# Will this change to a Trainium2 kernel pass its check?

The kernel runs 3 model parts in a row (dcn, ernie, nllbd) on the 8 cores of one Trainium2 chip. It is written with Tile and Bass and kept as a source tree under src/, which a build step joins into one file. The check builds it, runs it in the instruction-level simulator with the race detector on, and compares the outputs with a reference. The source before the change passes.

## The change

~~~diff
--- a/src/common/vectors.py
+++ b/src/common/vectors.py
@@ -2,22 +2,46 @@
 from src.common.stream import fetch
 class Vectors:
     def __init__(self, k, name, items, engine):
-        self.k, self.at, n = k, {}, 0
+        self.k, self.at, self.groups, moves = k, {}, [], []
         self.raw, self.tile = k.new(name + ".raw"), k.new(name + ".cols")
-        moves = []
         for key, views, m in items:
-            self.at[key] = n
+            if not self.groups or self.groups[-1][0] != m:
+                self.groups.append([m, 0])
+            g = len(self.groups) - 1
+            self.at[key] = g, self.groups[g][1]
             for v in views:
-                moves.append((self.raw[:, n : n + m], v.rearrange("(p m) -> p m", m=m)))
-                n += m
+                row = self.groups[g][1]
+                moves.append((self.rows(g)[row : row + 1], v.rearrange("(o n) -> o n", o=1)))
+                self.groups[g][1] += 1
+        self.first = [0]
+        for m, rows in self.groups:
+            self.first.append(self.first[-1] + m * even(rows))
         fetch(k.tc, engine, k.tc.alloc_semaphore(name.replace(".", "_")), moves, [self.raw])
-    def cast(self):
-        self.k.nc.vector.tensor_copy(self.tile[:], self.raw[:])
+    def rows(self, g):
+        at = 128 * sum(m for m, _ in self.groups[:g])
+        return self.raw[:, at : at + 128 * self.groups[g][0]]
+    def cast(self, bank):
+        nc, n = self.k.nc, self.first[-1]
+        pt = self.k.arena.bank(bank, (128, n), mybir.dt.bfloat16, name="turn")
+        for g, (m, rows) in enumerate(self.groups):
+            for b in range(m):
+                at = self.first[g] + b * even(rows)
+                nc.tensor.transpose(pt[:, at : at + rows], self.rows(g)[:rows, b::m], self.k.ident[:rows, :rows])
+        for g, (m, rows) in enumerate(self.groups):
+            blocks = slice(self.first[g], self.first[g + 1])
+            out, src = (t[:, blocks].rearrange("p (m r) -> p m r", m=m)[:, :, :rows] for t in (self.tile, pt))
+            nc.vector.tensor_copy(out, src)
+    def place(self, key, index):
+        g, row = self.at[key]
+        view, b = divmod(index, self.groups[g][0])
+        return self.first[g] + b * even(self.groups[g][1]) + row + view
     def col(self, key, index=0):
-        i = self.at[key] + index
+        i = self.place(key, index)
         return self.tile[:, i : i + 1]
     def add(self, key, other, n):
-        a, b = self.at[key], self.at[other]
-        t = self.tile
-        self.k.nc.vector.tensor_tensor(t[:, a : a + n], t[:, a : a + n], t[:, b : b + n], op=mybir.AluOpType.add)
+        step, t = even(self.groups[self.at[key][0]][1]), self.tile
+        a, b = (t[:, i : i + step * (n - 1) + 1 : step] for i in (self.place(key, 0), self.place(other, 0)))
+        self.k.nc.vector.tensor_tensor(a, a, b, op=mybir.AluOpType.add)
+def even(n):
+    return n + n % 2
 
--- a/src/dcn/load.py
+++ b/src/dcn/load.py
@@ -11,7 +11,8 @@
         if i in which:
             engine.dma_start(out=t[:, half, :], in_=c.rows_of(k.ins["dcn_x"], tile, span(col, c.HALF)))
 def vectors(k, engine):
-    v = {n: k.ins[f"dcn_b_{n}"] for n in ("c0", "c1", "c2", "d1", "d2", "d3", "n")} | {"g": k.ins["dcn_g_n"]}
+    v = {n: k.ins[f"dcn_b_{n}"] for n in ("c0", "c1", "c2", "d2", "d3", "n")}
+    v |= {"g": k.ins["dcn_g_n"], "d1": k.ins["dcn_b_d1"]}
     k.dcn_vec = Vectors(k, "dcn.vec", [(n, [a], a.shape[0] // 128) for n, a in v.items()], engine)
 def turn(k, h):
     tiles, out = [k[f"dcn.n{i}"] for i in range(3)], k.new(("dcn.x0o", "dcn.x0p")[h])
--- a/src/dcn/plan.py
+++ b/src/dcn/plan.py
@@ -7,8 +7,8 @@
     ("dcn.n0", (c.LEAD, 2, c.HALF), BF16, "dcn.load", "dcn.load"),
     ("dcn.n1", (c.NEXT, 2, c.HALF), BF16, "dcn.load", "dcn.load"),
     ("dcn.n2", (c.NEXT, 2, c.HALF), BF16, "dcn.load", "dcn.load"),
-    ("dcn.vec.raw", (128, 36), BF16, "dcn.load", "dcn.load"),
-    ("dcn.vec.cols", (128, 36), F32, "dcn.load", "dcn.d3"),
+    ("dcn.vec.raw", (7, 1536), BF16, "dcn.load", "dcn.load"),
+    ("dcn.vec.cols", (128, 48), F32, "dcn.load", "dcn.d3"),
     ("dcn.x0o", BLOCK, BF16, "dcn.load", "dcn.d2"),
     ("dcn.x0p", BLOCK, BF16, "dcn.load", "dcn.d2"),
     ("dcn.x1o", BLOCK, BF16, "dcn.c0", "dcn.d2"),
--- a/src/ernie/plan.py
+++ b/src/ernie/plan.py
@@ -6,7 +6,7 @@
 BOTH = (128, 2 * c.KT, c.TOK)
 QKV, ATTN = "ernie.qkv", "late.attn"
 BUFFERS = [
-    ("ernie.vec.raw", (128, 16), BF16, "dcn.load", "dcn.d3"),
+    ("ernie.vec.raw", (4, 512), BF16, "dcn.load", "dcn.d3"),
     ("ernie.vec.cols", (128, 16), F32, "dcn.load", "late.mlp"),
     ("ernie.tab.n", (c.TILE, 4, c.DIM // 2), BF16, "dcn.load", "dcn.d3"),
     ("ernie.tab.d", (c.TILE, 4, c.DIM), BF16, "dcn.load", "dcn.d3"),
--- a/src/ernie/tables.py
+++ b/src/ernie/tables.py
@@ -23,7 +23,7 @@
     k.ernie_vec = Vectors(k, "ernie.vec", items, engine)
 def build(k, bank):
     nc = k.nc
-    k.ernie_vec.cast()
+    k.ernie_vec.cast(bank)
     dup, n, tab = k.new("ernie.tab.d"), k["ernie.tab.n"], k.new("ernie.tab")
     pairs = n[:].rearrange("p a (f o) -> p (a f) o", o=1).broadcast_to([c.TILE, 4 * c.DIM // 2, 2])
     nc.vector.tensor_copy(dup[:].rearrange("p a (f o) -> p (a f) o", o=2), pairs)
--- a/src/nllbd/memory.py
+++ b/src/nllbd/memory.py
@@ -2,10 +2,10 @@
 from src.nllbd import config as c
 from src.nllbd import proj
 BF16 = mybir.dt.bfloat16
-def run(k, banks):
+def run(k, turned, banks):
     nc, n, t = k.nc, k.stream.get("nllbd.mem"), k.new("nllbd.mem.t")
     for i in range(c.KT):
-        pt = k.arena.bank(banks[i % 2], (128, c.MEM_TILES, 128), BF16, name="turn")
+        pt = k.arena.bank(turned[i % 2], (128, c.MEM_TILES, 128), BF16, name="turn")
         for j in range(c.MEM_TILES):
             nc.tensor.transpose(pt[:, j, :], n[:, j, i :: c.KT], k.ident[:])
         (nc.scalar.copy if i % 2 else nc.vector.tensor_copy)(t[:, i, :], pt[:].rearrange("p t n -> p (t n)"))
--- a/src/nllbd/plan.py
+++ b/src/nllbd/plan.py
@@ -7,11 +7,11 @@
 NORMS = ("g_a", "b_a", "g_c", "b_c", "g_m", "b_m")
 OWN = ("b_q", "b_k", "b_cq", "b_ck", "b_up")
 BIAS_ROWS = ("b_v", "b_cv", "b_o", "b_co", "b_down")
-ROWS = 8 * len(NORMS) + 4 + 4
+ROWS = 8 * len(NORMS) + 4 + 8
 SMALL = {"memory": ("ck", "cv"), "small": ("q", "k", "v", "o", "cq", "co")}
 MEM, RUN = "dcn.d3", "nllbd.run"
 BUFFERS = [
-    ("nllbd.vec.raw", (128, ROWS), BF16, "dcn.load", MEM),
+    ("nllbd.vec.raw", (6, 1664), BF16, "dcn.load", MEM),
     ("nllbd.vec.cols", (128, ROWS), F32, "dcn.load", RUN),
     ("nllbd.rows", (1, len(BIAS_ROWS), 128), BF16, "dcn.load", RUN),
     ("nllbd.tq", (c.POS, 1), F32, "dcn.load", MEM),
--- a/src/nllbd/tables.py
+++ b/src/nllbd/tables.py
@@ -5,9 +5,10 @@
 from src.nllbd import config as c
 from src.nllbd import plan
 ALU = mybir.AluOpType
-def fetch(k, engine):
+def vectors(k, engine):
     items = [(n, [k.ins["nllbd_" + n]], {"b_up": 4}.get(n, 8 if n in plan.NORMS else 1)) for n in plan.NORMS + plan.OWN]
     k.nllbd_vec = Vectors(k, "nllbd.vec", items, engine)
+def fetch(k, engine):
     rows, tq = k.new("nllbd.rows"), k.new("nllbd.tq")
     moves = [(rows[:, i, :], k.ins["nllbd_" + n].rearrange("(o n) -> o n", o=1)) for i, n in enumerate(plan.BIAS_ROWS)]
     places = 2 * np.arange(c.PART)[None, :] + np.arange(2)[:, None]
--- a/src/schedule.py
+++ b/src/schedule.py
@@ -51,8 +51,7 @@
         shared = [k[n][:] for n in landing] + [k.y0[:, :], k.y1[:, :]]
         me, other = Core(nc.sync), Core(nc.scalar)
         x = load.tiles(k)
-        load.fetch(k, x, 0, me, nc.sync, (0, 2))
-        load.fetch(k, x, 0, other, nc.scalar, (1,))
+        load.fetch(k, x, 0, me, nc.sync)
         load.fetch(k, x, 1, other, nc.scalar)
         load.vectors(k, nc.scalar)
         k.pipes = Pipes(tc)
@@ -88,42 +87,42 @@
     nc = k.nc
     warm.spin(k, 7, 36)
     load.turn(k, 0)
-    k.dcn_vec.cast()
+    load.turn(k, 1)
+    k.dcn_vec.cast(6)
     k.dcn_vec.add("d3", "n", dcn_config.KT)
-    c0 = cross.Layer(k, 0, [0, 1])
-    c0.part(0)
-    load.turn(k, 1)
-    c0.part(1)
-    c0.finish()
     ernie_tables.fetch(k, other, nc.scalar)
+    cross.layer(k, 0, [0, 1])
     deep.first(k, [2, 3, 4, 5])
     cross.layer(k, 1, [0, 1])
-    deep.share(k, "d2", k["dcn.h1o"], [2, 3])
+    nllbd_tables.vectors(k, nc.scalar)
+    deep.share(k, "d2", k["dcn.h1o"], [6, 7])
     nllbd_tables.fetch(k, nc.scalar)
     ernie, nllbd = ernie_plan.loads(k.ins, me), nllbd_plan.loads(k.ins, me)
     k.stream.follow(nllbd[:2] + ernie[:3])
     k.stream.depth = SLOW
     k.stream.follow(ernie[3:] + nllbd[2:])
-    cross.layer(k, 2, [0, 1])
-    second, h2 = deep.Own(k, "d2", k["dcn.h1o"], [4, 5], 2), k.new("dcn.h2o")
+    c2 = cross.Layer(k, 2, [0, 1])
+    c2.part(0)
+    second, h2 = deep.Own(k, "d2", k["dcn.h1o"], [2, 3], 2), k.new("dcn.h2o")
     second.product(0)
+    second.product(1)
+    c2.part(1)
+    c2.finish()
+    for bank in range(2):
+        second.close(bank)
+        deep.relu(k, second.acc, bank, "d2", h2)
     norm.center(k, 6)
-    second.product(1)
-    second.close(0)
-    deep.relu(k, second.acc, 0, "d2", h2)
-    second.close(1)
-    deep.relu(k, second.acc, 1, "d2", h2)
+    deep.share(k, "d3", h2, [4, 5])
     norm.variance(k, 7)
-    deep.share(k, "d3", h2, [2, 3])
-    third = deep.Own(k, "d3", h2, [0, 1, 4, 5], 1)
+    third = deep.Own(k, "d3", h2, [0, 1, 2, 3], 1)
     for m in range(dcn_config.KT):
         third.product(m)
-    norm.finish(k)
-    k.nllbd_vec.cast()
+    k.memory = memory.run(k, [4, 5], [2, 3])
+    steps(k.memory, 8)
+    k.nllbd_vec.cast(6)
     nllbd_tables.mask(k)
     ernie_tables.build(k, 6)
-    k.memory = memory.run(k, [2, 3])
-    steps(k.memory, 8)
+    norm.finish(k)
     for m in range(dcn_config.KT):
         third.close(m)
     warm.spin(k, 7, 40)
~~~

## Review

The diff reorders the calls in src/schedule.py, moves vector tables to a row layout and turns them through PSUM banks. This read follows the first hunk of src/schedule.py: in what order do the engines, banks and queues stand around the reordered calls?

~~~text
$ cat -n src/schedule.py | sed -n '30,109p'
30	    "late.attn": {"early.attn", "early.mlp", "nllbd.mem", "nllbd.run"},
31	    "late.mlp": {"early.mlp", "nllbd.mem", "nllbd.run"},
32	}
33	RING = 27
34	def buffers():
35	    ring = [("ring", (128, RING * SLOT // 2), BF16, STAGES[0], STAGES[-1])]
36	    fixed = [(n, s, d, STAGES[0], STAGES[-1]) for n, s, d in consts.BUFFERS]
37	    return ring + fixed + dcn_plan.BUFFERS + ernie_plan.BUFFERS + nllbd_plan.BUFFERS
38	def shards():
39	    return dcn_config.shards() | ernie_config.shards() | nllbd_config.shards()
40	def run(tc, ins, outs):
41	    nc = tc.nc
42	    k = Kernel(tc, ins, outs)
43	    with ExitStack() as stack:
44	        k.arena = Arena(tc, STAGES, buffers(), BESIDE)
45	        k.arena.open(stack)
46	        k.y0 = nc.dram_tensor("y0_rank0", [1024, 1024], BF16)
47	        k.y1 = nc.dram_tensor("y1_rank0", [768, 1024], BF16)
48	        landing = dcn_plan.SHARED + ernie_plan.SHARED + nllbd_plan.SHARED
49	        for name in landing:
50	            k.new(name)
51	        shared = [k[n][:] for n in landing] + [k.y0[:, :], k.y1[:, :]]
52	        me, other = Core(nc.sync), Core(nc.scalar)
53	        x = load.tiles(k)
54	        load.fetch(k, x, 0, me, nc.sync, (0, 2))
55	        load.fetch(k, x, 0, other, nc.scalar, (1,))
56	        load.fetch(k, x, 1, other, nc.scalar)
57	        load.vectors(k, nc.scalar)
58	        k.pipes = Pipes(tc)
59	        k.stream = Stream(tc, k.arena.sbuf_pool, k.arena.where["ring"], RING, nc.sync)
60	        dcn = dcn_plan.loads(ins, me)
61	        k.stream.follow(dcn[:4])
62	        k.stream.depth = CALM
63	        k.stream.follow(dcn[4:])
64	        consts.build(k)
65	        k.exchange = stack.enter_context(Exchange(tc, sems=26, shared=shared))
66	        norms.load_tables(k)
67	        stages(k, me, other)
68	def stages(k, me, other):
69	    with k.tc.manual_schedule(engines={ET.PE, ET.Activation, ET.DVE, ET.Pool, ET.SP}):
70	        first_layer(k, me, other)
71	        early, late = ernie_config.EARLY, ernie_config.LATE
72	        qkv.own(k)
73	        steps(k.memory)
74	        k.stream.release("nllbd.memory")
75	        qkv.peer(k)
76	        rest = other_work(k, late)
77	        fill = lambda gap: steps(rest, FILL.get(gap, 0))
78	        front(k, early, fill)
79	        layer.run(k, [4, 5, 6, 7], fill, lambda: stored_early(k), lambda: stored_late(k, rest))
80	        k.exchange.finish()
81	FILL = {"mo": 3, "x1": 2, "pp": 3, "over": 4, "norm a": 2, "softmax 0": 2, "m0": 3, "y0": 2}
82	FILL |= {"norm c": 1, "softmax 1": 1, "m1": 3, "y1": 1, "norm m": 2, "hid": 1}
83	def steps(work, n=None):
84	    for _ in work if n is None else range(n):
85	        if n is not None:
86	            next(work, None)
87	def first_layer(k, me, other):
88	    nc = k.nc
89	    warm.spin(k, 7, 36)
90	    load.turn(k, 0)
91	    k.dcn_vec.cast()
92	    k.dcn_vec.add("d3", "n", dcn_config.KT)
93	    c0 = cross.Layer(k, 0, [0, 1])
94	    c0.part(0)
95	    load.turn(k, 1)
96	    c0.part(1)
97	    c0.finish()
98	    ernie_tables.fetch(k, other, nc.scalar)
99	    deep.first(k, [2, 3, 4, 5])
100	    cross.layer(k, 1, [0, 1])
101	    deep.share(k, "d2", k["dcn.h1o"], [2, 3])
102	    nllbd_tables.fetch(k, nc.scalar)
103	    ernie, nllbd = ernie_plan.loads(k.ins, me), nllbd_plan.loads(k.ins, me)
104	    k.stream.follow(nllbd[:2] + ernie[:3])
105	    k.stream.depth = SLOW
106	    k.stream.follow(ernie[3:] + nllbd[2:])
107	    cross.layer(k, 2, [0, 1])
108	    second, h2 = deep.Own(k, "d2", k["dcn.h1o"], [4, 5], 2), k.new("dcn.h2o")
109	    second.product(0)
~~~

The order is shown: memory.run in first_layer is stepped 8 times, and line 73 finishes k.memory after qkv.own (line 72) and before qkv.peer (line 75). The diff gives memory.run two bank lists. Where does the generator in src/nllbd/memory.py take each bank, and what do its steps after the eighth hold open across qkv.own?

~~~text
$ cat -n src/nllbd/memory.py | sed -n '1,50p'
1	from concourse import mybir
2	from src.nllbd import config as c
3	from src.nllbd import proj
4	BF16 = mybir.dt.bfloat16
5	def run(k, banks):
6	    nc, n, t = k.nc, k.stream.get("nllbd.mem"), k.new("nllbd.mem.t")
7	    for i in range(c.KT):
8	        pt = k.arena.bank(banks[i % 2], (128, c.MEM_TILES, 128), BF16, name="turn")
9	        for j in range(c.MEM_TILES):
10	            nc.tensor.transpose(pt[:, j, :], n[:, j, i :: c.KT], k.ident[:])
11	        (nc.scalar.copy if i % 2 else nc.vector.tensor_copy)(t[:, i, :], pt[:].rearrange("p t n -> p (t n)"))
12	        if i == c.KT - 1:
13	            k.stream.release("nllbd.mem")
14	        yield
15	    proj.heads(k, proj.small(k, "ck"), t, "b_ck", k.new("nllbd.ck")[:], banks[0])
16	    yield
17	    proj.rows(k, proj.small(k, "cv"), t, c.MEM_TILES, "b_cv", k.new("nllbd.cv")[:], banks[1])
18	    yield
~~~

The generator takes a turned bank and copies it out in each step i; banks[0] and banks[1] serve proj.heads and proj.rows at lines 15 and 17, which follow the turns. The two lists of the diff are [4, 5] and [2, 3]. Line 73 of src/schedule.py runs them after qkv.own, so: which banks does src/ernie/qkv.py hold open across that call?

~~~text
$ cat -n src/ernie/qkv.py | sed -n '1,60p'
1	from concourse import mybir
2	from src.common import norms
3	from src.common.matmul import Accumulators, blocked, project
4	from src.ernie import config as c
5	F32 = mybir.dt.float32
6	ALU = mybir.AluOpType
7	KV, STAT, Q, ROT = 4, 5, (6, 7, 0, 1), (2, 3)
8	def own(k):
9	    k.new("ernie.gx"), k.new("ernie.sq")
10	    _scaled(k, 0, k["dcn.yo"][:, :, 64:])
11	    k.kv_acc = Accumulators(k, [KV], c.TOK, 2)
12	    k.q_acc = [Accumulators(k, [b], c.TOK, 2) for b in Q]
13	    _project(k, 0)
14	def _scaled(k, half, x):
15	    gx, sq = (k[n][:, half * c.KT : (half + 1) * c.KT, :] for n in ("ernie.gx", "ernie.sq"))
16	    norms.gain_and_square(k, x, gx, sq, lambda i: k.ernie_vec.col("g_a", half * c.KT + i))
17	def _project(k, half, kv=True, q=range(4)):
18	    first = half * c.KT
19	    how = dict(first=half == 0, last=half == 1)
20	    gx = k["ernie.gx"][:, first : first + c.KT]
21	    if kv:
22	        w = k.stream.get("ernie.kv")[:, half].rearrange("p m k c -> p k m c")
23	        project(k, k.kv_acc, range(2), [(w, 0, gx, c.KT)], **how)
24	    for g in q:
25	        w = blocked(k.stream.get(f"ernie.q.{half}")[:])
26	        project(k, k.q_acc[g], range(2), [(w, 0, gx, c.KT)], column=2 * g, **how)
27	def peer(k):
28	    nc = k.nc
29	    _scaled(k, 1, k["dcn.yp"][:])
30	    _project(k, 1, q=())
31	    r, tab = k.new("ernie.r"), k.new("ernie.tabr")
32	    ps = norms.column_sums(k, STAT, [k["ernie.sq"][:]], c.TOK)
33	    norms.rstd(k, r[:], ps[:], c.EPS, scale=1.0 / (2 * c.HALF))
34	    nc.vector.tensor_tensor(tab[:], k["ernie.tab"][:], norms.over(r[:], 2), op=ALU.mult)
35	    kv, copies, tmp = k.new("ernie.kv"), k.new("ernie.qs"), k.new("ernie.rope")
36	    nc.vector.tensor_tensor(kv[:, 1, :], k.kv_acc(1), r[:], op=ALU.mult)
37	    rope(k, kv[:, 0:1, :], k.kv_acc.tiles[0][:, 0:1, :], copies[:, 1, 0:1], tmp[:, 1, :, 0:1], ROT[1])
38	    k.stream.release("ernie.kv")
39	    kvall = k["ernie.kvall"]
40	    k.exchange.gather_half(lambda pair: kvall[:, pair], kv[:])
41	    q = k.new("ernie.q")
42	    for g in range(5):
43	        if g < 4:
44	            _project(k, 1, kv=False, q=(g,))
45	        if g:
46	            i, out = g - 1, q[:, :, 2 * g - 2 : 2 * g, :].rearrange("p s h n -> p h s n")
47	            rope(k, out, k.q_acc[i].tiles[0][:], copies[:, i % 2], tmp[:, i % 2], ROT[i % 2])
48	    k.stream.release("ernie.q.0", "ernie.q.1")
49	def rope(k, out, raw, copy, tmp, bank):
50	    nc, tab, n = k.nc, k["ernie.tabr"], raw.shape[1]
51	    cos, sin = (norms.over(tab[:, i, :], n) for i in range(2))
52	    nc.scalar.copy(copy, raw)
53	    rot = k.arena.bank(bank, (128, n, c.TOK), F32, name="rot")
54	    for i in range(n):
55	        nc.tensor.matmul(rot[:, i, :], lhsT=k["ernie.turn"][:], rhs=copy[:, i, :], start=i == 0, stop=i == n - 1)
56	    a, b = tmp[:, 0], tmp[:, 1]
57	    nc.vector.tensor_tensor(a, raw, cos, op=ALU.mult)
58	    nc.vector.tensor_tensor(b, rot[:], sin, op=ALU.mult)
59	    if len(out.shape) == 4:
60	        a, b = (x.rearrange("p h (s n) -> p h s n", n=c.ROWS) for x in (a, b))
~~~

The generator's later steps use only the second list. The diff also moves norm.finish behind two casts that take bank 6, the bank given to norm.center. Where are norm.center, norm.variance and norm.finish defined, and which other places in src take a bank by number?

~~~text
$ grep -rnE 'def (center|variance|finish|bank|spin|turn|build|mask|new|get|release|share|follow|fetch)\b|\.bank\(' src
src/ernie/tables.py:9:def fetch(k, core, engine):
src/ernie/tables.py:24:def build(k, bank):
src/ernie/tables.py:30:    pt = k.arena.bank(bank, (128, 4, c.TILE), BF16, name="turn")
src/ernie/attention.py:6:    pt = k.arena.bank(bank, (128, c.KEY_TILES, c.DIM), BF16, name="turn")
src/ernie/attention.py:42:            ps = k.arena.bank(at, (128, 4, 4, c.KEYS), F32, name="score")
src/ernie/attention.py:57:        pt = k.arena.bank(turned[turn % len(turned)], (128, c.KEY_TILES, 128), BF16, name="turn")
src/ernie/attention.py:63:        out = k.arena.bank(mixed[turn % len(mixed)], (128, 128), F32, name="mix")
src/ernie/qkv.py:53:    rot = k.arena.bank(bank, (128, n, c.TOK), F32, name="rot")
src/ernie/out.py:4:def turn(k, part, banks):
src/ernie/out.py:7:        pt = k.arena.bank(banks[t], (rows, c.KT, 128), BF16, name="turn")
src/nllbd/proj.py:18:    ps = k.arena.bank(bank, (n, tiles, c.OWN), F32, name="rows")
src/nllbd/inputs.py:29:        pt = k.arena.bank(bank, (128, 4, c.POS), mybir.dt.bfloat16, name="turn")
src/nllbd/tables.py:8:def fetch(k, engine):
src/nllbd/tables.py:17:def mask(k):
src/nllbd/mlp.py:12:        if acc.bank(m):
src/nllbd/mlp.py:20:        ps = k.arena.bank(bank, (c.POS, 512), name="part")
src/nllbd/memory.py:8:        pt = k.arena.bank(banks[i % 2], (128, c.MEM_TILES, 128), BF16, name="turn")
src/nllbd/attention.py:14:        s = k.arena.bank(banks[h], (c.POS, n), F32, name="score")
src/nllbd/attention.py:22:    mixed = k.arena.bank(banks[0], (128, c.POS), F32, name="mix")
src/nllbd/attention.py:24:        turned = k.arena.bank(banks[2 + h], (rows, tiles, c.POS), BF16, name="turn")
src/dcn/norm.py:6:def center(k, bank):
src/dcn/norm.py:14:def variance(k, bank):
src/dcn/norm.py:20:def finish(k):
src/dcn/cross.py:15:    def finish(self):
src/dcn/deep.py:15:            u.wait(k.nc.scalar, "filled", acc.bank(m) + 1)
src/dcn/deep.py:18:def share(k, name, x, banks):
src/dcn/load.py:8:def fetch(k, tiles, half, core, engine, which=range(3)):
src/dcn/load.py:16:def turn(k, h):
src/dcn/load.py:18:    pt = k.arena.bank(4 + h, (128, c.KT, c.ROWS), BF16, name="turn")
src/dcn/out.py:7:        pt = k.arena.bank(banks[i % len(banks)], (128, c.KT, 128), BF16, name="turn")
src/common/warm.py:2:def spin(k, bank, n):
src/common/warm.py:3:    ps = k.arena.bank(bank, (128, 256), mybir.dt.float32, name="spin")
src/common/arena.py:40:    def bank(self, index, shape, dtype=mybir.dt.float32, name="acc"):
src/common/stream.py:12:def fetch(tc, engine, sem, moves, tiles):
src/common/stream.py:47:    def follow(self, loads):
src/common/stream.py:53:    def get(self, name):
src/common/stream.py:58:    def release(self, *names):
src/common/routes.py:19:def share(masks, shares):
src/common/consts.py:10:def build(k):
src/common/matmul.py:33:        self.per, self.tiles = per, [k.arena.bank(b, (128, per, width), F32, name=name) for b in banks[:need]]
(44 lines in all)
~~~

qkv.own holds banks 4, 6, 7, 0 and 1 (lines 7, 11, 12), and STAT 5 with ROT 2 and 3 come in peer; the later memory steps use 2 and 3, so they share none of the open banks. Now norm.finish moves behind two casts on bank 6: does src/dcn/norm.py read the bank of center or of variance in finish?

~~~text
$ cat -n src/dcn/norm.py | sed -n '1,50p'
1	from concourse import mybir
2	from src.common import norms
3	from src.dcn import config as c
4	ALU = mybir.AluOpType
5	ACT = mybir.ActivationFunctionType
6	def center(k, bank):
7	    nc, x = k.nc, k["dcn.x3o"]
8	    own, send, cen, sq = (k.new("dcn." + n) for n in ("stat.o", "stat.s", "cen", "sq"))
9	    ps = norms.column_sums(k, bank, [x[:]], c.ROWS)
10	    nc.scalar.activation(own[:, 0, :], ps[:], ACT.Identity, scale=-1.0 / c.HALF)
11	    nc.vector.tensor_tensor(cen[:], x[:], norms.over(own[:, 0, :], c.KT), op=ALU.add)
12	    nc.vector.tensor_tensor(sq[:], cen[:], cen[:], op=ALU.mult)
13	    nc.scalar.activation(send[:, 0, :], ps[:], ACT.Identity, scale=1.0 / c.HALF)
14	def variance(k, bank):
15	    ps = norms.column_sums(k, bank, [k["dcn.sq"][:]], c.ROWS)
16	    own, send = k["dcn.stat.o"], k["dcn.stat.s"]
17	    k.nc.scalar.activation(send[:, 1, :], ps[:], ACT.Identity, scale=1.0 / c.HALF)
18	    k.exchange.swap([(k["dcn.stat.p"][:], send[:])])
19	    k.nc.scalar.activation(own[:, 1, :], ps[:], ACT.Identity, scale=1.0 / c.HALF)
20	def finish(k):
21	    nc, v = k.nc, k.dcn_vec
22	    both, ab = k.new("dcn.small"), k.new("dcn.ab")
23	    nc.vector.tensor_tensor(both[:, 0:2, :], k["dcn.stat.o"][:], k["dcn.stat.p"][:], op=ALU.add)
24	    d, var, sq = (both[:, i, :] for i in range(3))
25	    nc.vector.scalar_tensor_tensor(sq, d, 0.5, d, op0=ALU.mult, op1=ALU.mult)
26	    nc.vector.tensor_tensor(var, var, sq, op=ALU.add)
27	    norms.rstd(k, sq, var, c.EPS, scale=0.5, out=ab[:, 0, :])
28	    nc.vector.scalar_tensor_tensor(ab[:, 1, :], d, -0.5, ab[:, 0, :], op0=ALU.mult, op1=ALU.mult)
29	    t, out = k.new("dcn.t"), k.new("dcn.work")
30	    half = c.KT // 2
31	    for h in range(2):
32	        blocks = slice(h * half, (h + 1) * half)
33	        for op, i in ((ALU.mult, 0), (ALU.add, 1)):
34	            nc.vector.tensor_tensor(t[:, blocks], (t if i else k["dcn.cen"])[:, blocks], norms.over(ab[:, i, :], half), op=op)
35	        for m in range(h * half, (h + 1) * half):
36	            nc.scalar.activation(out[:, m, :], t[:, m, :], ACT.Identity, scale=v.col("g", m), bias=v.col("d3", m))
37	def output(k, acc):
38	    out, t = k.new("dcn.yo"), k["dcn.work"]
39	    for m in range(c.KT):
40	        k.nc.vector.tensor_tensor(out[:, m, :], acc(m), t[:, m, :], op=ALU.add)
41	    k.exchange.swap([(k["dcn.yp"][:, m, :], out[:, m, c.LEAD :]) for m in range(c.KT)])
~~~

The grep placed the bank allocator at src/common/arena.py:40. The changed kernel takes bank 6 for several short-lived tiles and lays new raw tables in SBUF. How does Arena place tiles per stage, and what happens to the previous tile of a bank when a new one is taken?

~~~text
$ cat -n src/common/arena.py | sed -n '1,75p'
1	from concourse import bass, mybir
2	LIMIT = 207 * 1024
3	BANKS = 8
4	BANK_BYTES = 2048
5	def _size(shape, dtype):
6	    n = mybir.dt.size(dtype)
7	    for d in shape[1:]:
8	        n *= d
9	    return -(-n // 64) * 64
10	class Arena:
11	    def __init__(self, tc, stages, buffers, beside):
12	        self.tc, self.where, self.specs, self.when = tc, {}, {}, {}
13	        place = {name: i for i, name in enumerate(stages)}
14	        for name, shape, dtype, first, last in buffers:
15	            assert name not in self.specs, name
16	            self.specs[name] = (shape, dtype)
17	            used = set(stages[place[first] : place[last] + 1])
18	            self.when[name] = used, used.union(*(beside.get(s, ()) for s in used))
19	        self._place()
20	    def _meet(self, a, b):
21	        (a, near_a), (b, near_b) = self.when[a], self.when[b]
22	        return bool(a & near_b or b & near_a)
23	    def _place(self):
24	        size = {n: _size(*spec) for n, spec in self.specs.items()}
25	        for name in sorted(size, key=lambda n: (-size[n], n)):
26	            at = 0
27	            for lo, hi in sorted((self.where[o], self.where[o] + size[o]) for o in self.where if self._meet(o, name)):
28	                if at + size[name] <= lo:
29	                    break
30	                at = max(at, hi)
31	            self.where[name] = at
32	        self.top = max(self.where[n] + size[n] for n in size)
33	        assert self.top <= LIMIT, f"SBUF plan needs {self.top} bytes per partition: {sorted((-s, n) for n, s in size.items())[:50]}"
34	    def open(self, stack):
35	        self.sbuf_pool = stack.enter_context(self.tc.tile_pool(name="arena", bufs=1))
36	        self.psum_pool = stack.enter_context(self.tc.tile_pool(name="banks", bufs=1, space=bass.MemoryType.PSUM))
37	    def sb(self, name):
38	        shape, dtype = self.specs[name]
39	        return self.sbuf_pool.tile(list(shape), dtype, name=name.replace(".", "_"), offset=self.where[name])
40	    def bank(self, index, shape, dtype=mybir.dt.float32, name="acc"):
41	        assert _size(shape, dtype) <= BANK_BYTES and index < BANKS, (index, shape)
42	        return self.psum_pool.tile(list(shape), dtype, name=name, offset=index * BANK_BYTES)
~~~

The diff rewrites Own and share calls with other banks and order, and the grep placed deep.share at src/dcn/deep.py:18. Where do Own.product, Own.close and share take their banks, and which exchange waits stand in them?

~~~text
$ cat -n src/dcn/deep.py | sed -n '1,60p'
1	from concourse import mybir
2	from src.common.matmul import Accumulators, project, strided
3	from src.common.pipeline import unit
4	from src.dcn import config as c
5	ACT = mybir.ActivationFunctionType
6	ALU = mybir.AluOpType
7	def first(k, banks):
8	    out, v = k.new("dcn.h1o"), k.dcn_vec
9	    loads, x = k.stream.both("dcn.d1"), [k["dcn.x0o"], k["dcn.x0p"]]
10	    w = [strided(t[:], 2 * c.KT) for t in loads]
11	    acc = Accumulators(k, banks, c.ROWS, 2 * c.KT)
12	    with unit(k, [*loads, *x], [out, v.tile, *acc.tiles]) as u:
13	        u.product(acc, range(acc.blocks), [(w[0], 0, x[0], c.KT), (w[1], 0, x[1], c.KT)])
14	        for m in range(acc.blocks):
15	            u.wait(k.nc.scalar, "filled", acc.bank(m) + 1)
16	            u.signal(k.nc.scalar.activation(out[:, m, :], acc(m), ACT.Relu, bias=v.col("d1", m)), "written")
17	    k.stream.release("dcn.d1.0", "dcn.d1.1")
18	def share(k, name, x, banks):
19	    nc, load, send = k.nc, k.stream.get(f"dcn.{name}.0"), k.new(f"dcn.{name}.s")
20	    acc = Accumulators(k, banks, c.ROWS, c.KT)
21	    with unit(k, [load, x], [send, *acc.tiles]) as u:
22	        u.product(acc, range(c.KT), [(strided(load[:], c.KT), 0, x, x.shape[1])])
23	        for b, (engine, copy) in enumerate(((nc.scalar, nc.scalar.copy), (nc.vector, nc.vector.tensor_copy))):
24	            u.wait(engine, "filled", b + 1)
25	            u.signal(copy(send[:, acc.per * b : acc.per * (b + 1)], acc.tiles[b][:]), "written")
26	    k.stream.release(f"dcn.{name}.0")
27	    k.exchange.swap([(k[f"dcn.{name}.p"][:], send[:])])
28	class Own:
29	    def __init__(self, k, name, x, banks, per):
30	        self.k, self.name, self.x, self.per = k, name, x, per
31	        self.acc = Accumulators(k, banks, 512 // per, c.KT, used=c.ROWS)
32	    def product(self, bank):
33	        k, w = self.k, strided(self.k.stream.get(f"dcn.{self.name}.1")[:], c.KT)
34	        ms = range(bank * self.per, (bank + 1) * self.per)
35	        project(k, self.acc, ms, [(w, 0, self.x, self.x.shape[1])], last=False)
36	        if bank == len(self.acc.tiles) - 1:
37	            k.stream.release(f"dcn.{self.name}.1")
38	    def close(self, bank):
39	        k, landed = self.k, self.k[f"dcn.{self.name}.p"]
40	        for m in range(bank * self.per, (bank + 1) * self.per):
41	            stop = self.acc.closes_bank(m)
42	            k.nc.tensor.matmul(self.acc(m), lhsT=k.ident[:], rhs=landed[:, m], start=False, stop=stop)
43	def relu(k, acc, bank, bias, out):
44	    nc, v = k.nc, k.dcn_vec
45	    for m in range(bank * acc.per, (bank + 1) * acc.per):
46	        if bank:
47	            nc.vector.tensor_scalar(out[:, m, :], acc(m), v.col(bias, m), 0.0, op0=ALU.add, op1=ALU.max)
48	        else:
49	            nc.scalar.activation(out[:, m, :], acc(m), ACT.Relu, bias=v.col(bias, m))
~~~

norm.finish reads stat.o, stat.p, cen and columns of dcn_vec, no PSUM bank, so bank 6 is free after center's readers at lines 10 and 13. Hazards now open: ring release order, lifetime of dcn.h2o against the third cross layer, counts of swaps and units. The diff splits c2 around second.product: which waits and tiles does Layer in src/dcn/cross.py (named by the grep) hold between its parts?

~~~text
$ cat -n src/dcn/cross.py | sed -n '1,50p'
1	from concourse import mybir
2	from src.common.matmul import Accumulators, project, strided
3	from src.dcn import config as c
4	ALU = mybir.AluOpType
5	class Layer:
6	    def __init__(self, k, i, banks):
7	        self.k, self.i = k, i
8	        self.acc = Accumulators(k, banks, c.ROWS, c.KT)
9	    def part(self, peer):
10	        k, i = self.k, self.i
11	        w = strided(k.stream.get(f"dcn.c{i}.{peer}")[:], c.KT)
12	        x = k[f"dcn.x{i}{'op'[peer]}"]
13	        project(k, self.acc, range(c.KT), [(w, 0, x, c.KT)], first=not peer, last=bool(peer))
14	        k.stream.release(f"dcn.c{i}.{peer}")
15	    def finish(self):
16	        k, i, acc, nc = self.k, self.i, self.acc, self.k.nc
17	        first, xo = k["dcn.x0o"], k[f"dcn.x{i}o"]
18	        out, tmp = k.new(f"dcn.x{i + 1}o"), k.new("dcn.tmp")
19	        for m in range(c.KT):
20	            bias = k.dcn_vec.col(f"c{i}", m)
21	            nc.vector.scalar_tensor_tensor(tmp[:, m, :], acc(m), bias, first[:, m, :], op0=ALU.add, op1=ALU.mult)
22	        nc.vector.tensor_tensor(out[:], tmp[:], xo[:], op=ALU.add)
23	        if i < 2:
24	            k.exchange.swap([(k[f"dcn.x{i + 1}p"][:], out[:])])
25	def layer(k, i, banks):
26	    run = Layer(k, i, banks)
27	    run.part(0)
28	    run.part(1)
29	    run.finish()
~~~

Layer.part gets and releases one weight load per part (lines 11 and 14), and finish creates x3o and dcn.tmp (line 18), now after k.new of dcn.h2o. So the order of ring gets and releases changes to c2.0, d2.1, c2.1. In src/dcn/plan.py of the diff, what order do the loads have, and which stages do h2o, tmp, x3o and the tables occupy?

~~~text
$ cat -n src/dcn/plan.py | sed -n '1,70p'
1	from concourse import mybir
2	from src.common.stream import columns, halves
3	from src.dcn import config as c
4	F32, BF16 = mybir.dt.float32, mybir.dt.bfloat16
5	BLOCK = (128, c.KT, c.ROWS)
6	BUFFERS = [
7	    ("dcn.n0", (c.LEAD, 2, c.HALF), BF16, "dcn.load", "dcn.load"),
8	    ("dcn.n1", (c.NEXT, 2, c.HALF), BF16, "dcn.load", "dcn.load"),
9	    ("dcn.n2", (c.NEXT, 2, c.HALF), BF16, "dcn.load", "dcn.load"),
10	    ("dcn.vec.raw", (128, 36), BF16, "dcn.load", "dcn.load"),
11	    ("dcn.vec.cols", (128, 36), F32, "dcn.load", "dcn.d3"),
12	    ("dcn.x0o", BLOCK, BF16, "dcn.load", "dcn.d2"),
13	    ("dcn.x0p", BLOCK, BF16, "dcn.load", "dcn.d2"),
14	    ("dcn.x1o", BLOCK, BF16, "dcn.c0", "dcn.d2"),
15	    ("dcn.x1p", BLOCK, BF16, "dcn.load", "dcn.c1"),
16	    ("dcn.x2o", BLOCK, BF16, "dcn.c1", "dcn.d2"),
17	    ("dcn.x2p", BLOCK, BF16, "dcn.load", "dcn.d2"),
18	    ("dcn.x3o", BLOCK, BF16, "dcn.d2", "dcn.d2"),
19	    ("dcn.h1o", (128, 2 * c.KT, c.ROWS), BF16, "dcn.d1", "dcn.d2"),
20	    ("dcn.h2o", BLOCK, BF16, "dcn.d2", "dcn.d3"),
21	    *((f"dcn.{n}.s", BLOCK, BF16, "dcn.d2", "ernie.qkv") for n in ("d2", "d3")),
22	    *((f"dcn.{n}.p", BLOCK, BF16, "dcn.load", "dcn.d3") for n in ("d2", "d3")),
23	    ("dcn.tmp", BLOCK, BF16, "dcn.load", "dcn.d2"),
24	    ("dcn.cen", BLOCK, BF16, "dcn.d2", "dcn.d3"),
25	    ("dcn.sq", BLOCK, BF16, "dcn.d2", "dcn.d2"),
26	    ("dcn.stat.o", (128, 2, c.ROWS), F32, "dcn.d2", "ernie.qkv"),
27	    ("dcn.stat.s", (128, 2, c.ROWS), F32, "dcn.d2", "ernie.qkv"),
28	    ("dcn.stat.p", (128, 2, c.ROWS), F32, "dcn.load", "dcn.d3"),
29	    ("dcn.work", BLOCK, F32, "dcn.d3", "dcn.d3"),
30	    ("dcn.t", BLOCK, BF16, "dcn.d3", "dcn.d3"),
31	    ("dcn.ab", (128, 2, c.ROWS), BF16, "dcn.d3", "dcn.d3"),
32	    ("dcn.small", (128, 3, c.ROWS), F32, "dcn.d3", "dcn.d3"),
33	    ("dcn.yo", BLOCK, BF16, "dcn.d3", "late.mlp"),
34	    ("dcn.yp", (128, c.KT, 2 * c.NEXT), BF16, "dcn.load", "ernie.qkv"),
35	    ("dcn.out0", (c.LEAD, c.HALF), BF16, "late.attn", "late.mlp"),
36	    ("dcn.out1", (c.NEXT, c.HALF), BF16, "late.attn", "late.mlp"),
37	    ("dcn.out2", (c.NEXT, c.HALF), BF16, "late.attn", "late.mlp"),
38	]
39	SHARED = ["dcn.x1p", "dcn.x2p", "dcn.d2.p", "dcn.d3.p", "dcn.stat.p", "dcn.yp"]
40	def loads(ins, core):
41	    w = {n: ins["dcn_w_" + n] for n in ("c0", "d1", "c1", "c2", "d2", "d3")}
42	    rows = {n: list(halves("dcn." + n, core, w[n], c.HALF)) for n in ("c0", "d1", "c1", "c2")}
43	    cols = {n: list(columns("dcn." + n, core, w[n], c.HALF)) for n in ("d2", "d3")}
44	    return [*rows["c0"], *rows["d1"], *rows["c1"], cols["d2"][0], *rows["c2"], cols["d2"][1], *cols["d3"]]
~~~

Line 44 loads c2.0, c2.1, then d2.1, while the changed kernel releases c2.0, d2.1, c2.1. Lines 18, 20, 23 give x3o, h2o and tmp the shared stage dcn.d2, so Arena keeps them apart; dcn.sq (line 25) ends in dcn.d2, before later dcn.d3 tiles. Does Stream in src/common/stream.py tolerate releases out of load order, and how does fetch count its moves?

~~~text
$ cat -n src/common/stream.py | sed -n '1,80p'
1	import math
2	from concourse import mybir
3	from src.common.spmd import span
4	SLOT = 4 * 1024
5	PIECE, FAST, CALM, SLOW, SEMS = 2048, 8, 5, 3, 13
6	def pieces(dst, src):
7	    rows, width = dst.shape[1], 2 * math.prod(dst.shape[2:])
8	    n = max(1, PIECE // width)
9	    for at in range(0, rows, n):
10	        to = min(at + n, rows)
11	        yield dst[:, at:to], src[:, at:to]
12	def fetch(tc, engine, sem, moves, tiles):
13	    with tc.tile_critical(done={(sem, 16 * len(moves)): tiles}):
14	        for dst, src in moves:
15	            engine.dma_start(out=dst, in_=src).then_inc(sem, 16)
16	class Load:
17	    def __init__(self, name, shape, parts):
18	        self.name, self.shape, self.parts = name, shape, parts
19	        self.slots = -(-2 * math.prod(shape) // SLOT)
20	class Stream:
21	    def __init__(self, tc, pool, base, slots, engine):
22	        self.tc, self.pool, self.base, self.n, self.engine = tc, pool, base, slots, engine
23	        self.sems = [tc.alloc_semaphore(f"move{i}") for i in range(SEMS)]
24	        self.loads, self.cursor, self.moves, self.depth = [], 0, 0, FAST
25	        self.owner = [None] * slots
26	        self.tiles = {}
27	    def take(self, load):
28	        at = self.cursor if self.cursor + load.slots <= self.n else 0
29	        if any(self.owner[at : at + load.slots]):
30	            return None
31	        self.owner[at : at + load.slots] = [load.name] * load.slots
32	        self.cursor = (at + load.slots) % self.n
33	        name, dtype = "w_" + load.name.replace(".", "_"), mybir.dt.bfloat16
34	        self.tiles[load.name] = self.pool.tile([128, *load.shape], dtype, name=name, offset=self.base + at * SLOT)
35	        return self.tiles[load.name]
36	    def issue(self, load, tile):
37	        moves = [piece for view, src in load.parts for piece in pieces(view(tile), src)]
38	        assert len(moves) + self.depth <= SEMS, load.name
39	        done = {(self.sems[(self.moves + i) % SEMS], 16): [tile] for i in range(len(moves))}
40	        with self.tc.tile_critical(done=done):
41	            for i, (dst, src) in enumerate(moves):
42	                turn, at = divmod(self.moves + i - self.depth, SEMS)
43	                if turn >= 0:
44	                    self.engine.wait_ge(self.sems[at], 16 if i >= self.depth else 16 * (turn + 1))
45	                self.engine.dma_start(out=dst, in_=src).then_inc(self.sems[(self.moves + i) % SEMS], 16)
46	        self.moves += len(moves)
47	    def follow(self, loads):
48	        self.loads += loads
49	        self.pump()
50	    def pump(self):
51	        while self.loads and (tile := self.take(self.loads[0])) is not None:
52	            self.issue(self.loads.pop(0), tile)
53	    def get(self, name):
54	        assert name in self.tiles, f"{name} is not loaded: the ring is too small or out of order"
55	        return self.tiles[name]
56	    def both(self, name):
57	        return self.get(name + ".0"), self.get(name + ".1")
58	    def release(self, *names):
59	        for name in names:
60	            assert name in self.owner, name
61	            self.owner = [None if o == name else o for o in self.owner]
62	        self.pump()
63	def packed(w, n):
64	    return w.rearrange("(p k) c -> p k c", k=n)
65	def halves(name, core, w, half):
66	    n = half // 128
67	    for i, start in enumerate(core.halves(half)):
68	        yield Load(f"{name}.{i}", (n, w.shape[1]), [(lambda t: t[:], packed(w[span(start, half), :], n))])
69	def columns(name, core, w, half):
70	    n = w.shape[0] // 128
71	    for i, start in enumerate(reversed(core.halves(half))):
72	        yield Load(f"{name}.{i}", (n, half), [(lambda t: t[:], packed(w[:, span(start, half)], n))])
~~~

release at lines 58-62 frees slots by name and pump keeps load order, so c2.0, d2.1, c2.1 is tolerated; fetch names 16 times its move count on its own semaphore as the done count of its tiles. Still open: the counts of units and swaps. src/dcn/deep.py line 3 imports unit from src.common.pipeline, and share moves to other banks. Do its counts or tile lists depend on the order of the units?

~~~text
$ cat -n src/common/pipeline.py | sed -n '1,60p'
1	from contextlib import contextmanager
2	from src.common.matmul import project
3	NAMES = ("filled", "half", "other", "written")
4	class Pipes:
5	    def __init__(self, tc):
6	        self.sets = [{n: tc.alloc_semaphore(f"{n}{i}") for n in NAMES} for i in range(2)]
7	        self.turn = 0
8	    def next(self):
9	        self.turn += 1
10	        return self.sets[self.turn % 2]
11	class Unit:
12	    def __init__(self, k, sems):
13	        self.k, self.sems, self.counts = k, sems, dict.fromkeys(NAMES, 0)
14	    def product(self, acc, ms, parts, column=0):
15	        project(self.k, acc, ms, parts, column=column, filled=lambda mm: self.signal(mm, "filled"))
16	    def signal(self, instruction, name):
17	        self.counts[name] += 1
18	        instruction.then_inc(self.sems[name], 1)
19	    def wait(self, engine, name, count):
20	        engine.wait_ge(self.sems[name], count)
21	@contextmanager
22	def unit(k, operands, tiles):
23	    done = {}
24	    u = Unit(k, k.pipes.next())
25	    with k.tc.tile_critical(done=done):
26	        yield u
27	        for name, count in u.counts.items():
28	            if count:
29	                done[(u.sems[name], count)] = {"filled": list(operands), "written": list(tiles)}.get(name, [])
~~~

Pipes.next (lines 8-10) alternates two sets; the unit order first, d2 share, d3 share is unchanged, and PE meets first's written count through h1o in the d2 share. Stat and d3 swaps change places, and tables change column layout. Which code in src consumes the vector tables, and how do the swap, wait and Exchange lines assign semaphores?

~~~text
$ grep -rnE '_vec\b|v\.tile|class Exchange|def swap|self\.sems|wait_ge|self\.exchange|vec\.raw|remote|nllbd\.mem\.t|MEM, "|, MEM\)' src
src/ernie/tables.py:23:    k.ernie_vec = Vectors(k, "ernie.vec", items, engine)
src/ernie/tables.py:26:    k.ernie_vec.cast()
src/ernie/plan.py:9:    ("ernie.vec.raw", (128, 16), BF16, "dcn.load", "dcn.d3"),
src/ernie/qkv.py:16:    norms.gain_and_square(k, x, gx, sq, lambda i: k.ernie_vec.col("g_a", half * c.KT + i))
src/ernie/oproj.py:27:    norms.gain_and_square(k, x, gx, sq, lambda i: k.ernie_vec.col("g_m", half * c.KT + i))
src/nllbd/proj.py:14:    k.nc.scalar.activation(out, acc(0), ACT.Identity, bias=k.nllbd_vec.col(bias))
src/nllbd/inputs.py:17:    nc, v = k.nc, k.nllbd_vec
src/nllbd/tables.py:10:    k.nllbd_vec = Vectors(k, "nllbd.vec", items, engine)
src/nllbd/mlp.py:11:        bias = k.nllbd_vec.col("b_up", m)
src/nllbd/plan.py:14:    ("nllbd.vec.raw", (128, ROWS), BF16, "dcn.load", MEM),
src/nllbd/plan.py:17:    ("nllbd.tq", (c.POS, 1), F32, "dcn.load", MEM),
src/nllbd/plan.py:18:    ("nllbd.tk", (c.POS, c.POS), F32, "dcn.load", MEM),
src/nllbd/plan.py:20:    ("nllbd.mem.t", (128, c.KT, c.MEM), BF16, MEM, "ernie.qkv"),
src/nllbd/memory.py:6:    nc, n, t = k.nc, k.stream.get("nllbd.mem"), k.new("nllbd.mem.t")
src/schedule.py:91:    k.dcn_vec.cast()
src/schedule.py:92:    k.dcn_vec.add("d3", "n", dcn_config.KT)
src/schedule.py:122:    k.nllbd_vec.cast()
src/dcn/norm.py:21:    nc, v = k.nc, k.dcn_vec
src/dcn/cross.py:20:            bias = k.dcn_vec.col(f"c{i}", m)
src/dcn/plan.py:10:    ("dcn.vec.raw", (128, 36), BF16, "dcn.load", "dcn.load"),
src/dcn/deep.py:8:    out, v = k.new("dcn.h1o"), k.dcn_vec
src/dcn/deep.py:12:    with unit(k, [*loads, *x], [out, v.tile, *acc.tiles]) as u:
src/dcn/deep.py:44:    nc, v = k.nc, k.dcn_vec
src/dcn/load.py:15:    k.dcn_vec = Vectors(k, "dcn.vec", [(n, [a], a.shape[0] // 128) for n, a in v.items()], engine)
src/common/stream.py:23:        self.sems = [tc.alloc_semaphore(f"move{i}") for i in range(SEMS)]
src/common/stream.py:39:        done = {(self.sems[(self.moves + i) % SEMS], 16): [tile] for i in range(len(moves))}
src/common/stream.py:44:                    self.engine.wait_ge(self.sems[at], 16 if i >= self.depth else 16 * (turn + 1))
src/common/stream.py:45:                self.engine.dma_start(out=dst, in_=src).then_inc(self.sems[(self.moves + i) % SEMS], 16)
src/common/exchange.py:6:class Exchange:
src/common/exchange.py:26:            self.c.remote_dma_fused(transfers, local_sem=done)
src/common/exchange.py:34:    def swap(self, pairs, late=3000):
src/common/exchange.py:70:        inc = self.c.remote_dma_broadcast_einops(dst, src, remote_sem=slot, local_sem=self.sent, **pattern)
src/common/exchange.py:72:        self.reads += self.tc.nc.gpsimd.remote_dma_broadcast_local_sem_inc
src/common/pipeline.py:13:        self.k, self.sems, self.counts = k, sems, dict.fromkeys(NAMES, 0)
src/common/pipeline.py:18:        instruction.then_inc(self.sems[name], 1)
src/common/pipeline.py:20:        engine.wait_ge(self.sems[name], count)
src/common/kernel.py:4:        self.arena = self.stream = self.exchange = self.pipes = None
~~~

The grep showed column reads of the tables through col in qkv.py, oproj.py, proj.py, mlp.py and cross.py; inputs.py line 17 was not opened. It located Exchange in src/common/exchange.py but did not show how semaphores are assigned to swaps. The SBUF total was not printed either. Does the check confirm that the reorder and the new row layout pass?

## Verdict

1. The change loads vectors as rows, turns them through PE, and reorders d2, d3, memory and norm work.
2. Layout: b::m in row order picks v[p*m+b], as "(p m)" did. Dcn has 7*4+8=36 columns, padded to 8*4+2*8=48; raw is 512+1024=1536 wide. Padding is not copied.
3. Memory: x3o, h2o and tmp share stage dcn.d2, so Arena separates them. dcn.vec.raw ends in dcn.load, and its cast precedes c0. nllbd.mem.t starts in dcn.d3, where the other raw tables still live.
4. Banks: center's readers of bank 6 stand at norm.py 10 and 13, and finish reads no bank. Later memory steps use 2 and 3; qkv.own holds 4, 6, 7, 0, 1.
5. Ring: release frees by name, so c2.0, d2.1, c2.1 is allowed.
6. Units: the order is unchanged. The d3 share reuses the set of first, whose banks 4 and 5 it takes; PE already met first's written count through h1o in the d2 share. This weighs most; Tile's own handling of the reuse was not read, so it is likely closed.
7. Open: stat and d3 swaps exchange order in exchange.py, the larger raw tables against LIMIT, and inputs.py. Each core makes the same order, so a failure is unlikely. The kernel likely passes.

Forecast: passes.

## The check

~~~text
tile_stack_dcn_ernie_nllbd.py: 39 modules, 1554 lines
Relative error of output 0 in the simulator: 4.452e-03
Relative error of output 1 in the simulator: 5.409e-03
Relative error of output 2 in the simulator: 6.410e-03
1 passed
~~~

## What the pass rests on

The kernel passed, so the forecast held. The choice to weigh is the second bank list [2, 3] of memory.run, since qkv.own keeps KV bank 4 open (qkv.py lines 7, 11) before the later memory steps run. What does lib/concourse/tile.py say of a new tile at an offset where a live tile lies, a stop of the build or a silent overwrite?

~~~text
$ grep -rnE 'release|overlap|offset' lib/concourse/tile.py
(library or docs, not printed)
~~~

The matches in lib/concourse/tile.py do not show what a new tile does to a live one at its offset. The pages in docs may describe the offset argument. Do they say when a tile's place is released, and what a later read of the older tile becomes?

~~~text
$ grep -rnE 'offset=|tile slot|same (bytes|place|slot|offset)|last (use|read|access)|another tile' docs
(library or docs, not printed)
~~~

The grep pointed to docs/trainium-docs/programming-models/02-tile.md, lines 48 to 64, where overlapping tiles with offsets are treated. Which is it, when the older tile at a bank still has reads left in a manual order: a cycle found at the build, or a run whose read finds other bytes?

~~~text
$ cat -n docs/trainium-docs/programming-models/02-tile.md | sed -n '44,66p'
(library or docs, not printed)
~~~

The page says of tiles placed with offset= that Tile holds back a tile's first write until every tile already written at those bytes has been used for the last time. In the manual order heads follows qkv.own (schedule.py line 73) and precedes peer, whose matmuls and reads use kv_acc on bank 4 (qkv.py 23, 36, 37). Does giving proj.heads bank 4 stop the build?

The second bank list, [2, 3], gives proj.heads and proj.rows banks that qkv.own does not hold. Their steps run between qkv.own and qkv.peer, while kv_acc on bank 4 is half accumulated. With heads on bank 4, its first write must wait for the last use of kv_acc, which is in peer. The manual order keeps peer's matmuls on PE behind heads, so each waits for the other and Tile's scheduler should report a deadlock at the build.

~~~diff
--- a/src/schedule.py
+++ b/src/schedule.py
@@ -117,7 +117,7 @@
     third = deep.Own(k, "d3", h2, [0, 1, 2, 3], 1)
     for m in range(dcn_config.KT):
         third.product(m)
-    k.memory = memory.run(k, [4, 5], [2, 3])
+    k.memory = memory.run(k, [4, 5], [4, 3])
     steps(k.memory, 8)
     k.nllbd_vec.cast(6)
     nllbd_tables.mask(k)
~~~

Deadlock at the build: Tile's scheduler stops with a message on a tile slot, the rows or acc tile of proj.heads on bank 4 waiting for the release of kv_acc; the simulator never runs.

~~~text
tile_stack_dcn_ernie_nllbd.py: 39 modules, 1554 lines
E   concourse.bass_interp.DeadlockException: Deadlock detected!
E   Tile w_nllbd_down_2052 (needed by I-5129, InstRemoteWaitInc from src/common/stream.py:40) is waiting for a slot of tag 'offset=73728 bytes=8192 bufs=1 align_bytes=32' of pool 'arena' (bufs=1); live tiles on the bytes of that tag's free slots: w_ernie_kv_1040, w_nllbd_memory_1031.
E   Tile acc_1975 (needed by I-1976, InstMatmult from src/common/matmul.py:18) is waiting for a slot of tag 'offset=8192 bytes=2048 bufs=1 align_bytes=32' of pool 'banks' (bufs=1); all of that tag's slots are held by acc_1929.
E   If the tiles on a line above must be live at the same time, raise bufs= for their tag or give some of them another tag.
E   If tiles on the same bytes must be live at the same time, give one of them other bytes, for example with offset= or a larger ring window.
Core 0 deadlocked waiting for tile slot w_nllbd_down_2052 (space=SB, bytes=1048576, tag=Some("offset=73728 bytes=8192 bufs=1 align_bytes=32_arena_95")) in I-5129
Core 0 deadlocked waiting for tile slot acc_1975 (space=PSUM, bytes=262144, tag=Some("offset=8192 bytes=2048 bufs=1 align_bytes=32_banks_98")) in I-1976
(cores stuck: [0]; every core's waits and its program are in check.log)
1 failed
~~~

## Why

The changed kernel passes with memory.run(k, [4, 5], [2, 3]): between qkv.own and qkv.peer, proj.heads and proj.rows take banks 2 and 3, while qkv.own has opened accumulators on banks 4, 6, 7, 0 and 1. With proj.heads alone moved to bank 4, the build deadlocked: acc_1975, needed by a matmul, waited for the slot at offset 8192 (4 times 2048), held by acc_1929. By its bank that is likely kv_acc, whose last uses stand in qkv.peer, behind the memory steps in the manual order. The runs do not isolate the row layout, the swap order or the other moves. In these runs the memory steps between qkv.own and qkv.peer held on banks that qkv.own had not opened, and failed with proj.heads on one that it had.

Read before the verdict: src/schedule.py:30-109, src/nllbd/memory.py:1-50, src/ernie/qkv.py:1-60, src/dcn/norm.py:1-50, src/common/arena.py:1-75, src/dcn/deep.py:1-60, src/dcn/cross.py:1-50, src/dcn/plan.py:1-70, src/common/stream.py:1-80, src/common/pipeline.py:1-60.
